# Will this change to a Trainium2 kernel pass its check?

The kernel runs 4 model parts in a row (lintf, samvit, mingru, tinystar) on the 8 cores of one Trainium2 chip. It is written with Tile and Bass and kept as a source tree under src/, which a build step joins into one file. The check builds it, runs it in the instruction-level simulator with the race detector on, and compares the outputs with a reference. The source before the change passes.

## The change

~~~diff
--- a/src/common/consts.py
+++ b/src/common/consts.py
@@ -1,3 +1,5 @@
+from src.common import mm
+from src.common.arena import bank
 from src.common.kit import BF, F32, OP, P
 PLAN = [
     ("const", "ident", [P, P], BF),
@@ -7,11 +9,15 @@
     ("const", "eps5", [P, 1], F32),
     ("const", "eps6", [P, 1], F32),
 ]
+def warm(k, s, n, b, after=(), cols=512):
+    row = k.t["ones"][:, 0:1].broadcast_to([P, cols])
+    mm.chain(s.pe, ((bank(k, b, [P, cols]), k.t["ones"][:], row) for _ in range(n)), after=after)
+    s.holds(k.t["ones"], k.banks[b])
 def make(k, s):
     ident, swap, ones, ones_bd = (k.t[n] for n in ("ident", "swap", "ones", "ones_bd"))
     a = s.pool.memset(ident[:], 0.0)
     a = s.pool.affine_select(ident[:], ident[:], [[-1, P]], OP.not_equal, 1.0, base=0, channel_multiplier=1, after=[a])
-    s.dve.memset(ones[:], 1.0)
+    first = s.dve.memset(ones[:], 1.0)
     s.dve.memset(k.t["eps5"][:], 1e-5)
     s.dve.memset(k.t["eps6"][:], 1e-6)
     b = s.dve.memset(ones_bd[:], 0.0)
@@ -20,4 +26,5 @@
     s.dve.tensor_copy(swap[:, 0:64], ident[:, 64:128], after=[a])
     s.dve.tensor_copy(swap[:, 64:128], ident[:, 0:64])
     s.holds(ident, swap, ones, ones_bd, k.t["eps5"], k.t["eps6"])
+    return first
 
--- a/src/common/norm.py
+++ b/src/common/norm.py
@@ -6,12 +6,15 @@
 def inverse_root(k, s, out, var, scale, eps, after, last=()):
     m = s.act.activation(out, var, ACT.Ln, bias=k.t[eps][:], scale=scale, after=after, last=last)
     return s.act.activation(out, out, ACT.Exp, scale=-0.5, after=[m])
+def reciprocal(k, s, out, in_, eps, after, last=()):
+    m = s.act.activation(out, in_, ACT.Ln, bias=k.t[eps][:] if eps else 0.0, after=after, last=last)
+    return s.act.activation(out, out, ACT.Exp, scale=-1.0, after=[m])
 def affine(s, who, out, in_, g, b, after):
     if who == "act":
         return s.act.activation(out, in_, ACT.Identity, bias=0.0 if b is None else b, scale=g, after=after)
     lane = s.dve if who == "dve" else s.pool
     return lane.tensor_scalar(out, in_, g, b, OP.mult, *([] if b is None else [OP.add]), after=after)
-def feature_norm(k, s, tag, x, xb, h, kts, width, eps, gain, shift, banks, after, share=("dve", "act")):
+def feature_norm(k, s, tag, x, xb, h, kts, width, eps, gain, shift, banks, after, share=("dve", "act", "pool")):
     _, nd, n = x.shape
     sq, t, rstd = k.t[f"{tag}_sq"], k.t[f"{tag}_t"], k.t[f"{tag}_rstd"]
     src, m = x, after[0]
--- a/src/common/rank0.py
+++ b/src/common/rank0.py
@@ -13,17 +13,22 @@
             chips[arm.logical // CORES] = chips.get(arm.logical // CORES, 0) + peer(arm).peer_dma_mask.bit_count()
     assert len(set(chips.values())) == 1, chips
     return sends * chips.popitem()[1]
-def send(k, name, pieces):
+def send(k, name, out, pieces):
+    gather = k.gathers[name]
     for arm in k.tc.SwitchCoreId([POOL], n=128):
         rank = arm.logical % CORES
-        if rank:
-            to = peer(arm)
-            for dst, src in pieces(rank):
-                k.cc.remote_dma(dst, src, remote_sem=k.cc_sem[name], pid=to.peer_pid, routing_id=to.peer_routing_id, dma_engine_mask=to.peer_dma_mask)
-def store(k, name, gather, sends, own, others):
+        to = peer(arm)
+        for at, src in pieces:
+            rows = slice(at(rank), at(rank) + src.shape[0])
+            if rank == 0:
+                k.pool.dma_start(out=out[rows, :], in_=src)
+            else:
+                k.cc.remote_dma(gather[rows, :], src, remote_sem=k.cc_sem[name], pid=to.peer_pid, routing_id=to.peer_routing_id, dma_engine_mask=to.peer_dma_mask)
+def store(k, name, out, pieces):
+    gather = k.gathers[name]
     for arm in k.tc.SwitchCoreId([POOL, SP], n=128):
         if arm.logical % CORES == 0:
-            k.cc.wait_inc(k.cc_sem[name], increments(sends), acquire=[gather[:, :]])
-            for dst, src in (*own, *others):
-                k.sp.dma_start(out=dst, in_=src)
+            k.cc.wait_inc(k.cc_sem[name], increments(len(pieces)), acquire=[gather[:, :]])
+            for at, _ in pieces:
+                k.sp.dma_start(out=out[at(1) : at(8), :], in_=gather[at(1) : at(8), :])
 
--- a/src/common/section.py
+++ b/src/common/section.py
@@ -26,6 +26,7 @@
         self.done, self.held = {}, []
         self.lanes = [Lane(n, getattr(k, n), k.sems[n], self.done) for n in NAMES]
         self.pe, self.act, self.dve, self.pool = self.lanes
+        self.sp = Lane("sp", k.sp, None, self.done)
     def holds(self, *tensors):
         self.held += [t[:] for t in tensors]
     def close(self):
--- a/src/common/vectors.py
+++ b/src/common/vectors.py
@@ -2,8 +2,8 @@
 from src.common.arena import bank
 from src.common.kit import BF, F32, P
 ROWS = {
-    "lintf": (("lintf_g_a", 4), ("lintf_b_a", 4), ("lintf_b_k", 4), ("lintf_b_v", 4), ("lintf_b_q", 4), ("lintf_b_o", 4),
-              ("lintf_g_m", 4), ("lintf_b_m", 4), ("lintf_b_mup", 16), ("lintf_b_mdown", 4)),
+    "first": (("lintf_g_a", 4), ("lintf_b_a", 4), ("lintf_b_k", 4), ("lintf_b_v", 4)),
+    "lintf": (("lintf_b_q", 4), ("lintf_b_o", 4), ("lintf_g_m", 4), ("lintf_b_m", 4), ("lintf_b_mup", 16), ("lintf_b_mdown", 4)),
     "samvit": (("samvit_g_a", 6), ("samvit_b_a", 6), ("samvit_b_q", 6), ("samvit_b_k", 6), ("samvit_b_v", 6), ("samvit_b_o", 6),
                ("samvit_g_m", 6), ("samvit_b_m", 6), ("samvit_b_up", 12), ("samvit_b_down", 6)),
     "mingru": (("mingru_g_a", 4), ("mingru_b_u", 1), ("mingru_b_f", 1), ("mingru_b_o", 4), ("mingru_g_m", 4)),
--- a/src/lintf/config.py
+++ b/src/lintf/config.py
@@ -3,5 +3,5 @@
 KT = 4
 HT = 16
 EPS = "eps5"
-DEN_EPS = 1e-6
+DEN_EPS = "eps6"
 
--- a/src/lintf/mix.py
+++ b/src/lintf/mix.py
@@ -1,4 +1,4 @@
-from src.common import mm
+from src.common import mm, norm
 from src.common.arena import bank
 from src.common.kit import OP, P
 from src.lintf import plan
@@ -21,9 +21,8 @@
     m = mm.chain(s.pe, [(den, k.t["ones_bd"][:], qk[:].rearrange("p a b -> p (a b)"))], after=[m])
     n = mm.chain(s.pe, ((num[:, i, :], k.t["lin_sbd"][:, i, :], q[:, i, cols]) for i in range(KT)), after=[top, low])
     flat = r[:].rearrange("p a b -> p (a b)")
-    m = s.dve.tensor_scalar_add(flat, den, DEN_EPS, after=[m], last=[k.banks[b["den"]]])
-    m = s.dve.reciprocal(flat, flat, after=[m])
+    m = norm.reciprocal(k, s, flat, den, DEN_EPS, [m], last=[k.banks[b["den"]]])
     m = s.dve.tensor_tensor(mix[:], num, r[:], OP.mult, after=[m, n], last=[k.banks[b["num"]]])
-    s.holds(q, qk, r, k.t["lin_sbd"], k.t["lin_ksum"], k.t["ones_bd"])
+    s.holds(q, qk, r, k.t["lin_sbd"], k.t["lin_ksum"], k.t["ones_bd"], k.t[DEN_EPS])
     return m
 
--- a/src/lintf/norm_in.py
+++ b/src/lintf/norm_in.py
@@ -3,11 +3,13 @@
 from src.common.kit import BF, OP, P
 from src.lintf import plan
 from src.lintf.config import EPS, KT
-def run(k, s):
-    x, st, mv, rs, xn, h = (k.t["lin_" + n] for n in ("x", "st", "mv", "rs", "xn", "h"))
+def stats(k, s):
+    x, st, mv, rs = (k.t["lin_" + n] for n in ("x", "st", "mv", "rs"))
     a = s.dve.bn_stats(st[:], x[:])
     a = s.dve.bn_aggr(mv[:], st[:], after=[a])
-    m = norm.inverse_root(k, s, rs[:], mv[:, 1:2], 1.0, EPS, [a])
+    return norm.inverse_root(k, s, rs[:], mv[:, 1:2], 1.0, EPS, [a])
+def run(k, s, m):
+    x, st, mv, rs, xn, h = (k.t["lin_" + n] for n in ("x", "st", "mv", "rs", "xn", "h"))
     ready = []
     for g in range(2):
         at = slice(g * 256, g * 256 + 256)
@@ -18,7 +20,7 @@
             j = 2 * g + i
             g_, b_ = vectors.column(k, "lintf_g_a", j), vectors.column(k, "lintf_b_a", j)
             ready.append(norm.affine(s, ("dve", "act")[g], h[:, j, :], tp[:, i, :], g_, b_, [b]))
-    s.holds(x, st, mv, rs, xn, h, *(k.banks[b] for b in plan.TP), k.t["ident"], k.t["cols_lintf"], k.t[EPS])
+    s.holds(x, st, mv, rs, xn, h, *(k.banks[b] for b in plan.TP), k.t["ident"], k.t["cols_first"], k.t[EPS])
     assert len(ready) == KT
     return ready
 
--- a/src/lintf/state.py
+++ b/src/lintf/state.py
@@ -28,5 +28,5 @@
         copy(part[0:64, at, 0:64], sp[0:64, :, 0:64], after=[m])
         copy(part[64:128, at, 0:64], sp[64:128, :, 64:128])
         copy(part[:, at, 64:65], sp[:, :, 128:129])
-    s.holds(k.t["lin_h"], kk, v, part, tmp, k.t["vec_lintf"], k.t["ident"], k.slot_of["lin_wk"], *(k.banks[b] for b in (plan.K, plan.V, *plan.STATE)))
+    s.holds(k.t["lin_h"], kk, v, part, tmp, k.t["vec_first"], k.t["ident"], k.slot_of["lin_wk"], *(k.banks[b] for b in (plan.K, plan.V, *plan.STATE)))
 
--- a/src/mingru/stats.py
+++ b/src/mingru/stats.py
@@ -6,8 +6,8 @@
 def fold_gain(k, s):
     w = k.w["min_w3"]
     for kt in range(KT):
-        s.pool.tensor_scalar(w[:, kt], w[:, kt], vectors.column(k, "mingru_g_a", kt), None, OP.mult)
-    s.pool.tensor_scalar(k.t["min_halfb"][:], vectors.column(k, "mingru_b_f"), 1.5, 0.5, OP.add, OP.mult)
+        s.dve.tensor_scalar(w[:, kt], w[:, kt], vectors.column(k, "mingru_g_a", kt), None, OP.mult)
+    s.dve.tensor_scalar(k.t["min_halfb"][:], vectors.column(k, "mingru_b_f"), 1.5, 0.5, OP.add, OP.mult)
     s.holds(k.slot_of["min_w3"], k.t["min_halfb"], k.t["cols_mingru"])
 def roots(k, s):
     y, sq, rs = k.t["sam_y"], k.t["min_ssq"], k.t["min_srs"]
--- a/src/outputs.py
+++ b/src/outputs.py
@@ -14,14 +14,8 @@
         return [(lambda r: r * FIRST, rows[0:FIRST]), (lambda r: 8 * FIRST + r * LAST, rows[FIRST:])]
     return [(lambda r: r * 12, k.t["tin_rows"][:])]
 def send(k, name, which=None):
-    gather = k.gathers[name]
-    chosen = parts(k, name) if which is None else [parts(k, name)[which]]
-    rank0.send(k, name, lambda r: [(gather[at(r) : at(r) + rows.shape[0], :], rows) for at, rows in chosen])
+    pieces = parts(k, name)
+    rank0.send(k, name, k.outs[int(name[1])], pieces if which is None else [pieces[which]])
 def store(k, name):
-    out, gather, own, others = k.outs[int(name[1])], k.gathers[name], [], []
-    for at, rows in parts(k, name):
-        n = rows.shape[0]
-        own.append((out[at(0) : at(0) + n, :], rows))
-        others.append((out[at(1) : at(8), :], gather[at(1) : at(8), :]))
-    rank0.store(k, name, gather, len(own), own, others)
+    rank0.store(k, name, k.outs[int(name[1])], parts(k, name))
 
--- a/src/samvit/attention.py
+++ b/src/samvit/attention.py
@@ -1,4 +1,4 @@
-from src.common import mm
+from src.common import mm, norm
 from src.common.arena import bank
 from src.common.kit import ACT, BF, OP, P, X
 from src.samvit import plan
@@ -31,7 +31,7 @@
         md = mm.chain(s.pe, [(den[a : a + 64], k.t["ones"][:, a : a + 64], pt[:, :, a : a + 64])], after=flat)
     for a in (0, 64):
         m = mm.chain(s.pe, ((out[a : a + 64, i, :], v[:, 128 * i + a : 128 * i + a + 64], pt[:, i, a : a + 64]) for i in range(KT)))
-    md = s.dve.reciprocal(rinv[:], den, after=[md], last=[k.banks[plan.DEN]])
+    md = norm.reciprocal(k, s, rinv[:], den, None, [md], last=[k.banks[plan.DEN]])
     m = s.dve.tensor_tensor(mix[:], out, rinv[:], OP.mult, after=[m, md], last=[k.banks[plan.MIX]])
     s.holds(*(k.t["sam_" + n] for n in ("q", "k", "v", "pb", "mx", "p", "pt", "rinv", "rev")), k.t["ident"], k.t["ones"])
     return m
--- a/src/samvit/bias.py
+++ b/src/samvit/bias.py
@@ -1,8 +1,8 @@
 from concourse.bass import AP
 from src.common.kit import OP, P
-def load(k, queue):
+def load(k, queue, pid):
     pb, table = k.t["sam_pb"], k.ins["samvit_pos_bias"][:, :].tensor
-    odd = k.pid % 2
+    odd = pid % 2
     for a in range(2):
         for other in range(2):
             at = a * 1023 + (512 - odd * 128 if other else 448)
--- a/src/schedule.py
+++ b/src/schedule.py
@@ -30,30 +30,38 @@
         k = Kit(tc, ins, outs)
         es.enter_context(arena.placed(k, PLANS, SLOTS))
         k.gathers = outputs.gathers(k)
-        k.pid = k.nc.partition_id()
         es.enter_context(exchange.opened(k, k.gathers))
         es.enter_context(tc.manual_schedule())
         stream = Stream(k)
-        loads = iter([*lin_loads.loads(ins), *sam_loads.loads(ins), *min_loads.loads(ins), *tin_loads.loads(ins)])
+        loads = [*lin_loads.loads(ins), *sam_loads.loads(ins), *min_loads.loads(ins), *tin_loads.loads(ins)]
+        loads.insert(16, tin_loads.past(ins, "k"))
+        loads.insert(22, tin_loads.past(ins, "v"))
+        loads = iter(loads)
         take = lambda n: stream.run(next(loads) for _ in range(n))
         setup.first(k)
+        take(3)
+        vectors.load(k, "samvit", k.sp)
+        take(7)
+        vectors.load(k, "mingru", k.sp)
+        vectors.load(k, "tinystar", k.sp)
         take(6)
         setup.zeros(k)
-        setup.later(k)
-        take(10)
         lintf(k, take)
         samvit(k, take)
         mingru(k, take)
         tinystar(k, take)
 def lintf(k, take):
     with section(k, "lin_in") as s:
-        state.run(k, s, norm_in.run(k, s))
-    take(1)
+        stats = norm_in.stats(k, s)
+        vectors.columns(k, s, "first", 7)
+        state.run(k, s, norm_in.run(k, s, stats))
     exchange.all_gather(k, "state", k.t["lin_parts"][:], k.t["lin_part"][:].rearrange("p a b -> p (a b)"), "R p c -> S p R c")
     with section(k, "lin_q") as s:
         query.run(k, s)
-    with section(k, "sam_cols") as s:
-        vectors.columns(k, s, "samvit", 7)
+        consts.warm(k, s, 8, 1)
+    for name, b in (("lintf", 2), ("samvit", 3)):
+        with section(k, f"cols_{name}") as s:
+            vectors.columns(k, s, name, b)
     with section(k, "lin_state") as s:
         marks = mix.state(k, s)
         xf, ready = lin_second.attend(k, s, 1, mix.mixed(k, s, 1, *marks))
@@ -85,11 +93,9 @@
     exchange.pair_swap(k, "hidden_in", [(k.t["sam_hh"][:, 1], k.t["sam_hh"][:, 0])])
     lintf_first_half(k, 1)
     outputs.send(k, "y0", 0)
-    take(4)
+    take(2)
     with section(k, "sam_mlp") as s:
         sam_second.mlp(k, s)
-    take(4)
-    outputs.store(k, "y0")
     exchange.pair_swap(k, "sums", [(k.t["sam_recv"][:], k.t["sam_send"][:])])
     tables.use(k, "ln_exp")
     with section(k, "min_cols") as s:
@@ -98,7 +104,6 @@
         stats.fold_gain(k, s)
     with section(k, "sam_finish") as s:
         sam_second.finish(k, s)
-    take(1)
 def mingru(k, take):
     flat = "p a b -> p (a b)"
     exchange.all_gather(k, "x", k.t["min_x"][:], k.t["sam_y"][:, 0:4, :].rearrange(flat), "R p c -> S p R c")
@@ -114,15 +119,19 @@
     outputs.send(k, "y1")
     with section(k, "min_gates") as s:
         gates.run(k, s)
+    take(3)
+    outputs.store(k, "y0")
     tables.use(k, "ln_exp")
     exchange.all_to_all(k, "z", k.t["min_z"][:], k.t["min_zs"][:].rearrange(flat), "R p (S c) -> S p R c")
     with section(k, "min_own") as s:
         own.run(k, s)
     with section(k, "tin_turn") as s:
         tin_keys.turn(k, s, range(6))
+    with section(k, "min_second") as s:
+        marks = min_second.attend(k, s)
+        min_second.mlp(k, s, *marks)
+    take(5)
     outputs.store(k, "y1")
-    with section(k, "min_second") as s:
-        min_second.mlp(k, s, *min_second.attend(k, s))
     tables.use(k, "ln_exp")
 def tinystar(k, take):
     flat = "p a b -> p (a b)"
--- a/src/setup.py
+++ b/src/setup.py
@@ -4,28 +4,24 @@
 from src.samvit import bias as sam_bias
 from src.tinystar import keys as tin_keys
 def first(k):
-    x = k.t["lin_x"]
+    for name in vectors.ROWS:
+        k.dve.memset(k.t[f"vec_{name}"][:], 0.0)
+    vectors.load(k, "first", k.sp)
+    pid, x = k.act.partition_id(), k.t["lin_x"]
     for half in range(2):
-        k.sp.dma_start(out=x[half * 64 : half * 64 + 64, :], in_=k.ins["lintf_x"][ds(k.pid * 64 + half * 512, 64), :])
-    with section(k, "consts") as s:
-        consts.make(k, s)
-    k.pool.memset(k.t["vec_lintf"][:], 0.0)
+        k.act.dma_start(out=x[half * 64 : half * 64 + 64, :], in_=k.ins["lintf_x"][ds(pid * 64 + half * 512, 64), :])
     vectors.load(k, "lintf", k.act)
     tables.use(k, "ln_exp")
-    k.pool.memset(k.t["lin_v"][:, :, 128:129], 1.0)
-    with section(k, "lin_cols") as s:
-        vectors.columns(k, s, "lintf", 7)
-    k.pool.memset(k.t["lin_sbd"][:], 0.0)
+    with section(k, "consts") as s:
+        consts.warm(k, s, 16, 0, [consts.make(k, s)])
+    k.dve.memset(k.t["lin_v"][:, :, 128:129], 1.0)
+    k.dve.memset(k.t["lin_sbd"][:], 0.0)
+    sam_bias.load(k, k.act, pid)
 def zeros(k):
-    for name in ("vec_samvit", "vec_mingru", "vec_tinystar", "sam_q"):
-        k.pool.memset(k.t[name][:], 0.0)
+    k.pool.memset(k.t["sam_q"][:], 0.0)
     with section(k, "reversal") as s:
         sam_bias.reversal(k, s)
     with section(k, "masks") as s:
         tin_keys.masks(k, s)
-def later(k):
-    vectors.load(k, "samvit", k.sp)
-    sam_bias.load(k, k.sp)
-    vectors.load(k, "mingru", k.sp)
-    vectors.load(k, "tinystar", k.sp)
+    k.pid = k.pool.partition_id()
 
--- a/src/tinystar/attention.py
+++ b/src/tinystar/attention.py
@@ -1,4 +1,4 @@
-from src.common import mm
+from src.common import mm, norm
 from src.common.arena import bank
 from src.common.kit import ACT, BF, OP, P, X
 from src.tinystar import plan
@@ -52,7 +52,7 @@
     mms += [(out[:, c * 24 : c * 24 + 24], tail[:, c, :], p[:, 5, c * 24 : c * 24 + 24], [ready[5]]) for c in range(PAIRS)]
     md = mm.chain(s.pe, ((den, k.t["ones"][:, 0:64], p[:, j, :], [ready[j]]) for j in range(7)))
     m = mm.chain(s.pe, mms + [(out, vn[:], p[:, 6, :], [new_value])])
-    md = s.dve.reciprocal(rinv[:], den, after=[md], last=[k.banks[plan.DEN]])
+    md = norm.reciprocal(k, s, rinv[:], den, None, [md], last=[k.banks[plan.DEN]])
     cut = lambda t, u: t[:, :].rearrange("p (b t u) -> p u t b", u=2, t=KT)[:, u]
     odd = s.dve.tensor_tensor(low[:], cut(out, 1), cut(rinv, 1), OP.mult, after=[m, md])
     even = s.dve.tensor_tensor(mix[0:64], cut(out, 0), cut(rinv, 0), OP.mult, last=[k.banks[plan.MIX]])
--- a/src/tinystar/loads.py
+++ b/src/tinystar/loads.py
@@ -3,10 +3,10 @@
     main = whole(past[:, 0, 0:640, :].rearrange("b (p j) e -> p b (j e)", j=5), 12, 320)
     tail = past[:, 0, 640:704, :].rearrange("(c a) p e -> a p c e", a=2)
     return main, ([(lambda v, a=a: v[a * 64 : a * 64 + 64], tail[a]) for a in range(2)], (6, 64))
+def past(ins, c):
+    main, tail = cache(ins[f"tinystar_{c}_past"])
+    return [(f"tin_{c}", main), (f"tin_{c}_tail", tail)]
 def loads(ins):
-    for c in "kv":
-        main, tail = cache(ins[f"tinystar_{c}_past"])
-        yield [(f"tin_{c}", main), (f"tin_{c}_tail", tail)]
     yield [("tin_wq", cols(ins["tinystar_w_q"]))]
     yield [("tin_wk", cols(ins["tinystar_w_k"])), ("tin_wv", cols(ins["tinystar_w_v"]))]
     yield [("tin_wo", cols(ins["tinystar_w_o"]))]
~~~

## Review

The change moves loads, vector tiles and stores between queues and engines. In what order do sections, loads and sends stand in lines 1 to 80 of src/schedule.py before the change?

~~~text
$ cat -n src/schedule.py | sed -n '1,80p'
1	from contextlib import ExitStack
2	from src import outputs, setup
3	from src.common import arena, consts, exchange, rows, tables, vectors
4	from src.common.kit import Kit
5	from src.common.section import section
6	from src.common.stream import Stream
7	from src.lintf import loads as lin_loads
8	from src.lintf import mix, norm_in, query, state
9	from src.lintf import plan as lin_plan
10	from src.lintf import second as lin_second
11	from src.mingru import gates, own, stats
12	from src.mingru import loads as min_loads
13	from src.mingru import plan as min_plan
14	from src.mingru import second as min_second
15	from src.samvit import attention as sam_attention
16	from src.samvit import loads as sam_loads
17	from src.samvit import plan as sam_plan
18	from src.samvit import project_in
19	from src.samvit import second as sam_second
20	from src.tinystar import attention as tin_attention
21	from src.tinystar import keys as tin_keys
22	from src.tinystar import loads as tin_loads
23	from src.tinystar import plan as tin_plan
24	from src.tinystar import queries
25	from src.tinystar import second as tin_second
26	SLOTS = 16
27	PLANS = (consts.PLAN, vectors.PLAN, lin_plan.TENSORS, sam_plan.TENSORS, min_plan.TENSORS, tin_plan.TENSORS)
28	def run(tc, ins, outs):
29	    with ExitStack() as es:
30	        k = Kit(tc, ins, outs)
31	        es.enter_context(arena.placed(k, PLANS, SLOTS))
32	        k.gathers = outputs.gathers(k)
33	        k.pid = k.nc.partition_id()
34	        es.enter_context(exchange.opened(k, k.gathers))
35	        es.enter_context(tc.manual_schedule())
36	        stream = Stream(k)
37	        loads = iter([*lin_loads.loads(ins), *sam_loads.loads(ins), *min_loads.loads(ins), *tin_loads.loads(ins)])
38	        take = lambda n: stream.run(next(loads) for _ in range(n))
39	        setup.first(k)
40	        take(6)
41	        setup.zeros(k)
42	        setup.later(k)
43	        take(10)
44	        lintf(k, take)
45	        samvit(k, take)
46	        mingru(k, take)
47	        tinystar(k, take)
48	def lintf(k, take):
49	    with section(k, "lin_in") as s:
50	        state.run(k, s, norm_in.run(k, s))
51	    take(1)
52	    exchange.all_gather(k, "state", k.t["lin_parts"][:], k.t["lin_part"][:].rearrange("p a b -> p (a b)"), "R p c -> S p R c")
53	    with section(k, "lin_q") as s:
54	        query.run(k, s)
55	    with section(k, "sam_cols") as s:
56	        vectors.columns(k, s, "samvit", 7)
57	    with section(k, "lin_state") as s:
58	        marks = mix.state(k, s)
59	        xf, ready = lin_second.attend(k, s, 1, mix.mixed(k, s, 1, *marks))
60	        tables.use(k, "gelu")
61	        lin_second.mlp(k, s, 1, xf, ready)
62	    tables.use(k, "ln_exp")
63	def lintf_first_half(k, part, marks=None):
64	    if part == 0:
65	        with section(k, "lin_attend0") as s:
66	            return lin_second.attend(k, s, 0, mix.mixed(k, s, 0, None, None, None))
67	    with section(k, "lin_mlp0") as s:
68	        m = lin_second.mlp(k, s, 0, None, [None] * 4)
69	        rows.to_rows(k, s, k.t["lin_y0"], k.t["lin_rows0"][:], lin_plan.REST[0]["rows"], [m])
70	        s.holds(k.t["lin_rows0"], k.t["ident"])
71	def samvit(k, take):
72	    with section(k, "sam_kv") as s:
73	        project_in.keys_values(k, s)
74	    exchange.pair_swap(k, "kv", [(k.t["sam_k"][:, 1], k.t["sam_k"][:, 0]), (k.t["sam_v"][64:128, :], k.t["sam_v"][0:64, :])])
75	    with section(k, "sam_q") as s:
76	        project_in.queries(k, s)
77	        rows.to_rows(k, s, k.t["lin_y1"], k.t["lin_rows1"][:], lin_plan.REST[1]["rows"])
78	        s.holds(k.t["lin_rows1"], k.t["lin_y1"])
79	    outputs.send(k, "y0", 1)
80	    lintf_first_half(k, 0)
~~~

The second half of src/schedule.py is needed too. Where do the stores of y0 and y1 and the gathers stand in lines 80 to 150?

~~~text
$ cat -n src/schedule.py | sed -n '80,150p'
80	    lintf_first_half(k, 0)
81	    take(1)
82	    with section(k, "sam_attention") as s:
83	        sam_second.attend(k, s, sam_attention.run(k, s))
84	    tables.use(k, "gelu")
85	    exchange.pair_swap(k, "hidden_in", [(k.t["sam_hh"][:, 1], k.t["sam_hh"][:, 0])])
86	    lintf_first_half(k, 1)
87	    outputs.send(k, "y0", 0)
88	    take(4)
89	    with section(k, "sam_mlp") as s:
90	        sam_second.mlp(k, s)
91	    take(4)
92	    outputs.store(k, "y0")
93	    exchange.pair_swap(k, "sums", [(k.t["sam_recv"][:], k.t["sam_send"][:])])
94	    tables.use(k, "ln_exp")
95	    with section(k, "min_cols") as s:
96	        vectors.columns(k, s, "mingru", 0)
97	    with section(k, "min_gain") as s:
98	        stats.fold_gain(k, s)
99	    with section(k, "sam_finish") as s:
100	        sam_second.finish(k, s)
101	    take(1)
102	def mingru(k, take):
103	    flat = "p a b -> p (a b)"
104	    exchange.all_gather(k, "x", k.t["min_x"][:], k.t["sam_y"][:, 0:4, :].rearrange(flat), "R p c -> S p R c")
105	    with section(k, "min_roots") as s:
106	        stats.roots(k, s)
107	    tables.use(k, "silu")
108	    exchange.all_gather(k, "roots", k.t["min_r"][:], k.t["min_srs"][:], "R p c -> S p R c")
109	    with section(k, "sam_rows") as s:
110	        rows.to_rows(k, s, k.t["sam_y"], k.t["sam_rows"][:], sam_plan.ROWS)
111	        s.holds(k.t["sam_y"], k.t["sam_rows"], k.t["ident"])
112	    with section(k, "tin_cols") as s:
113	        vectors.columns(k, s, "tinystar", 1)
114	    outputs.send(k, "y1")
115	    with section(k, "min_gates") as s:
116	        gates.run(k, s)
117	    tables.use(k, "ln_exp")
118	    exchange.all_to_all(k, "z", k.t["min_z"][:], k.t["min_zs"][:].rearrange(flat), "R p (S c) -> S p R c")
119	    with section(k, "min_own") as s:
120	        own.run(k, s)
121	    with section(k, "tin_turn") as s:
122	        tin_keys.turn(k, s, range(6))
123	    outputs.store(k, "y1")
124	    with section(k, "min_second") as s:
125	        min_second.mlp(k, s, *min_second.attend(k, s))
126	    tables.use(k, "ln_exp")
127	def tinystar(k, take):
128	    flat = "p a b -> p (a b)"
129	    with section(k, "tin_attention") as s:
130	        ready = queries.normed(k, s)
131	        q = queries.spread_heads(k, s, ready)
132	        mk, mv = queries.new_key_value(k, s)
133	        p = tin_attention.probabilities(k, s, tin_attention.maxima(k, s, q, mk))
134	        tin_second.attend(k, s, tin_attention.values(k, s, p, mv))
135	    tables.use(k, "gelu")
136	    exchange.all_gather(k, "step", k.t["tin_hh"][:], k.t["tin_hn"][:].rearrange(flat), "R p c -> S p R c")
137	    with section(k, "min_rows") as s:
138	        rows.to_rows(k, s, k.t["min_y"], k.t["min_rows"][:], min_plan.ROWS)
139	        s.holds(k.t["min_y"], k.t["min_rows"], k.t["ident"])
140	    outputs.send(k, "y2")
141	    with section(k, "tin_mlp") as s:
142	        tin_second.mlp(k, s)
143	    exchange.all_to_all(k, "step_sums", k.t["tin_parts"][:], k.t["tin_part"][:].rearrange(flat), "R p (S c) -> S p R c")
144	    outputs.store(k, "y2")
145	    with section(k, "tin_finish") as s:
146	        m = tin_second.finish(k, s)
147	        rows.to_rows(k, s, k.t["tin_y"], k.t["tin_rows"][:], tin_plan.ROWS, [m])
148	        s.holds(k.t["tin_rows"])
149	    outputs.send(k, "y3")
150	    outputs.store(k, "y3")
~~~

SLOTS is 16 at line 26 of src/schedule.py. The diff reorders the weight loads and splits the vector loads around them. How does src/common/stream.py place loads into slots and on which queue?

~~~text
$ cat -n src/common/stream.py | sed -n '1,37p'
1	from math import prod
2	from src.common.arena import SLOT
3	from src.common.kit import P
4	PATTERNS = {1: ("p (a) -> p a",), 2: ("p (a b) -> p a b",), 3: ("p (a b c) -> p a b c",)}
5	def whole(src, *shape):
6	    return [(lambda v: v, src)], shape
7	def cols(w, lo=0, hi=None):
8	    hi = w.shape[1] if hi is None else hi
9	    return whole(w[:, lo:hi].rearrange("(k p) n -> p k n", p=P), w.shape[0] // P, hi - lo)
10	def rows(w, lo, hi):
11	    return whole(w[lo * P : hi * P, :].rearrange("(k p) n -> p k n", p=P), hi - lo, w.shape[1])
12	def side_by_side(*ws):
13	    kk, n = ws[0].shape
14	    pieces = [(lambda v, i=i: v[:, :, i, :], w[:, :].rearrange("(k p) n -> p k n", p=P)) for i, w in enumerate(ws)]
15	    return pieces, (kk // P, len(ws), n)
16	class Stream:
17	    def __init__(self, k):
18	        self.k, self.next = k, 0
19	        self.sems = [k.tc.alloc_semaphore(f"slot{i}") for i in range(len(k.slots))]
20	    def load(self, group):
21	        k, i = self.k, self.next % len(self.k.slots)
22	        slot, at, n, done = k.slots[i], 0, 0, {}
23	        with k.tc.tile_critical(name=f"load{self.next}", done=done):
24	            for name, (pieces, shape) in group:
25	                size = prod(shape)
26	                view = slot[:, at : at + size].rearrange(*PATTERNS[len(shape)], **dict(zip("abc", shape)))
27	                for select, src in pieces:
28	                    k.sp.dma_start(out=select(view), in_=src).then_inc(self.sems[i], 16)
29	                    n += 16
30	                k.w[name], k.slot_of[name] = view, slot
31	                at += size
32	            assert at <= SLOT, group
33	            done[(self.sems[i], n)] = [slot[:]]
34	        self.next += 1
35	    def run(self, groups):
36	        for group in groups:
37	            self.load(group)
~~~

The diff splits the row group lintf into first and lintf. How does src/common/vectors.py load the rows, find a column and size the tiles?

~~~text
$ cat -n src/common/vectors.py | sed -n '1,38p'
1	from src.common import mm
2	from src.common.arena import bank
3	from src.common.kit import BF, F32, P
4	ROWS = {
5	    "lintf": (("lintf_g_a", 4), ("lintf_b_a", 4), ("lintf_b_k", 4), ("lintf_b_v", 4), ("lintf_b_q", 4), ("lintf_b_o", 4),
6	              ("lintf_g_m", 4), ("lintf_b_m", 4), ("lintf_b_mup", 16), ("lintf_b_mdown", 4)),
7	    "samvit": (("samvit_g_a", 6), ("samvit_b_a", 6), ("samvit_b_q", 6), ("samvit_b_k", 6), ("samvit_b_v", 6), ("samvit_b_o", 6),
8	               ("samvit_g_m", 6), ("samvit_b_m", 6), ("samvit_b_up", 12), ("samvit_b_down", 6)),
9	    "mingru": (("mingru_g_a", 4), ("mingru_b_u", 1), ("mingru_b_f", 1), ("mingru_b_o", 4), ("mingru_g_m", 4)),
10	    "tinystar": (("tinystar_g_a", 6), ("tinystar_b_a", 6), ("tinystar_b_q", 6), ("tinystar_b_kv", 1), ("tinystar_b_o", 6),
11	                 ("tinystar_g_m", 6), ("tinystar_b_m", 6), ("tinystar_b_up", 3), ("tinystar_b_down", 6)),
12	}
13	PLACE = {name: (layer, sum(n for _, n in rows[:i])) for layer, rows in ROWS.items() for i, (name, _) in enumerate(rows)}
14	def load(k, layer, queue):
15	    vec = k.t[f"vec_{layer}"]
16	    for name, n in ROWS[layer]:
17	        at = PLACE[name][1]
18	        if name == "tinystar_b_kv":
19	            queue.dma_start(out=vec[at : at + 1, 0:64], in_=k.ins["tinystar_b_k"][None, :])
20	            queue.dma_start(out=vec[at : at + 1, 64:128], in_=k.ins["tinystar_b_v"][None, :])
21	        else:
22	            queue.dma_start(out=vec[at : at + n, :], in_=k.ins[name].rearrange("(c n) -> c n", n=P))
23	def column(k, name, chunk=0):
24	    layer, at = PLACE[name]
25	    return k.t[f"cols_{layer}"][:, at + chunk : at + chunk + 1]
26	def bias_mm(k, out, name, chunk, n):
27	    layer, at = PLACE[name]
28	    return out, k.t[f"vec_{layer}"][:], k.t["ident"][:, at + chunk : at + chunk + 1].broadcast_to([P, n])
29	def bias_row_mm(k, out, name, chunk, m):
30	    layer, at = PLACE[name]
31	    return out, k.t["ident"][:, at + chunk : at + chunk + 1].broadcast_to([P, m]), k.t[f"vec_{layer}"][:]
32	PLAN = [("const", f"vec_{layer}", [P, P], BF) for layer in ROWS] + [("const", f"cols_{layer}", [P, 80], F32) for layer in ROWS]
33	def columns(k, s, layer, b):
34	    tp = bank(k, b, [P, P], BF)
35	    m = mm.transposes(s.pe, [(tp, k.t[f"vec_{layer}"][:])], k.t["ident"][:])
36	    cols = k.t[f"cols_{layer}"]
37	    s.dve.tensor_copy(cols[:], tp[:, 0:80], after=[m])
38	    s.holds(k.t[f"vec_{layer}"], cols, k.t["ident"], k.banks[b])
~~~

Hazards opened so far: cols_lintf is now written after lin_q; warm writes bank 1 in lin_q; rank 0 calls peer; slot reuse; SBUF size; Pool in feature_norm. Does src/lintf/query.py read cols_lintf, and which bank does it use?

~~~text
$ cat -n src/lintf/query.py | sed -n '1,15p'
1	from src.common import mm, vectors
2	from src.common.arena import bank
3	from src.common.kit import P
4	from src.lintf import plan
5	from src.lintf.config import KT
6	from src.lintf.state import elu1
7	def run(k, s):
8	    h, wq, q = k.t["lin_h"], k.w["lin_wq"], k.t["lin_q"]
9	    out = bank(k, plan.Q, [P, KT, P])
10	    mms = [vectors.bias_mm(k, out[:, m, :], "lintf_b_q", m, P) for m in range(KT)]
11	    mms += mm.features(lambda m: out[:, m, :], lambda kt, m: wq[:, kt, m * P : (m + 1) * P], lambda kt: h[:, kt, :], range(KT), range(KT))
12	    m = mm.chain(s.pe, mms)
13	    flat = "p a b -> p (a b)"
14	    elu1(k, s, q[:].rearrange(flat), out.rearrange(flat), k.t["lin_min"][:], [m])
15	    s.holds(h, q, k.t["lin_min"], k.t["vec_lintf"], k.t["ident"], k.slot_of["lin_wq"], k.banks[plan.Q])
~~~

query.py reads vec_lintf, not cols_lintf, and uses bank plan.Q. Slots are dealt in order of loading, modulo 16, so the order and number of load groups decide which slot each take overwrites. Which groups does src/samvit/loads.py yield, in what order?

~~~text
$ grep -rnE 'yield|return|for |\[\(|past|^def' src/samvit/loads.py
2:def loads(ins):
3:    for w in "kvq":
4:        yield [("sam_w" + w, cols(ins["samvit_w_" + w]))]
5:    yield [("sam_wo", cols(ins["samvit_w_o"]))]
6:    for i in range(2):
7:        yield [(f"sam_up{i}", cols(ins["samvit_w_up"], i * 768, i * 768 + 768))]
8:    for i in range(2):
9:        yield [(f"sam_down{i}", rows(ins["samvit_w_down"], i * 6, i * 6 + 6))]
~~~

The diff adds Pool to the default share of feature_norm. How does src/common/norm.py spread the work over share, and do the shared steps read PSUM?

~~~text
$ cat -n src/common/norm.py | sed -n '1,31p'
1	from src.common import mm, vectors
2	from src.common.arena import bank
3	from src.common.kit import ACT, OP, P
4	def spread(ap, n, m):
5	    return ap.unsqueeze(1).broadcast_to([P, n, m])
6	def inverse_root(k, s, out, var, scale, eps, after, last=()):
7	    m = s.act.activation(out, var, ACT.Ln, bias=k.t[eps][:], scale=scale, after=after, last=last)
8	    return s.act.activation(out, out, ACT.Exp, scale=-0.5, after=[m])
9	def affine(s, who, out, in_, g, b, after):
10	    if who == "act":
11	        return s.act.activation(out, in_, ACT.Identity, bias=0.0 if b is None else b, scale=g, after=after)
12	    lane = s.dve if who == "dve" else s.pool
13	    return lane.tensor_scalar(out, in_, g, b, OP.mult, *([] if b is None else [OP.add]), after=after)
14	def feature_norm(k, s, tag, x, xb, h, kts, width, eps, gain, shift, banks, after, share=("dve", "act")):
15	    _, nd, n = x.shape
16	    sq, t, rstd = k.t[f"{tag}_sq"], k.t[f"{tag}_t"], k.t[f"{tag}_rstd"]
17	    src, m = x, after[0]
18	    if shift is not None:
19	        tot = bank(k, banks[0], [P, n])
20	        m = mm.chain(s.pe, ((tot, k.t["ones"][:], xb[:, kt, :]) for kt in kts), after=[after[1]])
21	        src = k.t[f"{tag}_c"][:]
22	        m = s.dve.scalar_tensor_tensor(src, spread(tot, nd, n), -1.0 / width, x, OP.mult, OP.add, after=[m, after[0]], last=[k.banks[banks[0]]])
23	    m = s.act.activation(sq[:], src, ACT.Square, after=[m])
24	    var = bank(k, banks[1], [P, n])
25	    m = mm.chain(s.pe, ((var, k.t["ones"][:], sq[:, kt, :]) for kt in kts), after=[m], last=[sq])
26	    m = inverse_root(k, s, rstd[:], var, 1.0 / width, eps, [m], last=[k.banks[banks[1]]])
27	    m = s.dve.tensor_tensor(t[:], src, spread(rstd[:], nd, n), OP.mult, after=[m])
28	    return [
29	        affine(s, share[i % len(share)], h[:, i, :], t[:, kt, :], vectors.column(k, gain, i), None if shift is None else vectors.column(k, shift, i), [m])
30	        for i, kt in enumerate(kts)
31	    ]
~~~

samvit yields eight groups. How many groups does src/lintf/loads.py yield?

~~~text
$ cat -n src/lintf/loads.py | sed -n '1,8p'
1	from src.common.stream import cols, rows
2	def loads(ins):
3	    yield [("lin_wk", cols(ins["lintf_w_k"])), ("lin_wv", cols(ins["lintf_w_v"]))]
4	    yield [("lin_wq", cols(ins["lintf_w_q"])), ("lin_wo", cols(ins["lintf_w_o"]))]
5	    for i in range(2):
6	        yield [(f"lin_up{i}", cols(ins["lintf_w_mup"], i * 1024, i * 1024 + 1024))]
7	    for i in range(2):
8	        yield [(f"lin_down{i}", rows(ins["lintf_w_mdown"], i * 8, i * 8 + 8))]
~~~

Slot reuse needs the full list of groups, and samvit's are wk, wv, wq, wo, up0, up1, down0 and down1. Which groups does src/mingru/loads.py yield?

~~~text
$ cat -n src/mingru/loads.py | sed -n '1,9p'
1	from src.common.stream import cols, rows, side_by_side
2	def loads(ins):
3	    yield [("min_w3", side_by_side(*(ins["mingru_w_" + c] for c in "yuf")))]
4	    yield [("min_wo", rows(ins["mingru_w_o"], 0, 8))]
5	    for i in range(3):
6	        at = i * 512, i * 512 + 512
7	        yield [(f"min_gate{i}", cols(ins["mingru_w_mgate"], *at)), (f"min_up{i}", cols(ins["mingru_w_mup"], *at))]
8	    yield [("min_down0", rows(ins["mingru_w_mdown"], 0, 8))]
9	    yield [("min_down1", rows(ins["mingru_w_mdown"], 8, 12))]
~~~

The diff takes the two past groups out of tinystar's loads and inserts them at 16 and 22. How many groups remain in src/tinystar/loads.py?

~~~text
$ cat -n src/tinystar/loads.py | sed -n '1,13p'
1	from src.common.stream import cols, rows, whole
2	def cache(past):
3	    main = whole(past[:, 0, 0:640, :].rearrange("b (p j) e -> p b (j e)", j=5), 12, 320)
4	    tail = past[:, 0, 640:704, :].rearrange("(c a) p e -> a p c e", a=2)
5	    return main, ([(lambda v, a=a: v[a * 64 : a * 64 + 64], tail[a]) for a in range(2)], (6, 64))
6	def loads(ins):
7	    for c in "kv":
8	        main, tail = cache(ins[f"tinystar_{c}_past"])
9	        yield [(f"tin_{c}", main), (f"tin_{c}_tail", tail)]
10	    yield [("tin_wq", cols(ins["tinystar_w_q"]))]
11	    yield [("tin_wk", cols(ins["tinystar_w_k"])), ("tin_wv", cols(ins["tinystar_w_v"]))]
12	    yield [("tin_wo", cols(ins["tinystar_w_o"]))]
13	    yield [("tin_up0", cols(ins["tinystar_w_up"])), ("tin_down0", rows(ins["tinystar_w_down"], 0, 3))]
~~~

All 27 groups are covered by takes of 3, 7, 6, 1, 2, 3 and 5. norm_in.run now reads cols_first in the section that writes it. Which engine makes lin_xn before the transposes, so that ACT's affine waits past DVE's column copy?

~~~text
$ cat -n src/lintf/norm_in.py | sed -n '1,23p'
1	from src.common import mm, norm, vectors
2	from src.common.arena import bank
3	from src.common.kit import BF, OP, P
4	from src.lintf import plan
5	from src.lintf.config import EPS, KT
6	def run(k, s):
7	    x, st, mv, rs, xn, h = (k.t["lin_" + n] for n in ("x", "st", "mv", "rs", "xn", "h"))
8	    a = s.dve.bn_stats(st[:], x[:])
9	    a = s.dve.bn_aggr(mv[:], st[:], after=[a])
10	    m = norm.inverse_root(k, s, rs[:], mv[:, 1:2], 1.0, EPS, [a])
11	    ready = []
12	    for g in range(2):
13	        at = slice(g * 256, g * 256 + 256)
14	        a = s.dve.tensor_scalar(xn[:, at], x[:, at], mv[:, 0:1], rs[:], OP.subtract, OP.mult, after=[m])
15	        tp = bank(k, plan.TP[g], [P, 2, P], BF)
16	        b = mm.transposes(s.pe, ((tp[:, i, :], xn[:, (2 * g + i) * P : (2 * g + i + 1) * P]) for i in range(2)), k.t["ident"][:], after=[a])
17	        for i in range(2):
18	            j = 2 * g + i
19	            g_, b_ = vectors.column(k, "lintf_g_a", j), vectors.column(k, "lintf_b_a", j)
20	            ready.append(norm.affine(s, ("dve", "act")[g], h[:, j, :], tp[:, i, :], g_, b_, [b]))
21	    s.holds(x, st, mv, rs, xn, h, *(k.banks[b] for b in plan.TP), k.t["ident"], k.t["cols_lintf"], k.t[EPS])
22	    assert len(ready) == KT
23	    return ready
~~~

DVE makes xn behind the column copy, so ACT's affine is ordered. In keys_values Pool now writes some of sam_h, in the affine steps that end feature_norm. Do the projections in src/samvit/project_in.py wait for each part of ready?

~~~text
$ cat -n src/samvit/project_in.py | sed -n '1,25p'
1	from src.common import mm, norm, project, vectors
2	from src.common.arena import bank
3	from src.common.kit import P
4	from src.samvit import plan
5	from src.samvit.config import EPS, FOLD, KT, N, SCALE, WIDTH
6	def keys_values(k, s):
7	    y, h = k.t["lin_y1"], k.t["sam_h"]
8	    ready = norm.feature_norm(k, s, "sam_a", y[:], y[:], h, FOLD, WIDTH, EPS, "samvit_g_a", "samvit_b_a", plan.NORM_A, (None, None))
9	    k_all, v_all, wv = k.t["sam_k"], k.t["sam_v"], k.w["sam_wv"]
10	    out, m = project.project(k, s, plan.K, mm.column_blocks([k.w["sam_wk"]], KT), lambda kt: h[:, kt, :], KT, KT, N, "samvit_b_k", ready=lambda kt: [ready[kt]])
11	    s.act.copy(k_all[:, 0], out, after=[m], last=[k.banks[plan.K]])
12	    for g in range(2):
13	        b, at = plan.V[g], slice(g * 384, g * 384 + 384)
14	        out = bank(k, b, [N, 384])
15	        mms = [vectors.bias_row_mm(k, out[:, c * P : (c + 1) * P], "samvit_b_v", 3 * g + c, N) for c in range(3)]
16	        m = mm.chain(s.pe, mms + [(out, h[:, kt, :], wv[:, kt, at]) for kt in range(KT)])
17	        (s.dve.tensor_copy, s.act.copy)[g](v_all[0:N, at], out, after=[m])
18	    s.holds(y, h, k_all, v_all, *(k.t["sam_a_" + n] for n in ("sq", "c", "t", "rstd")), *(k.banks[b] for b in plan.V))
19	    s.holds(*(k.t[n] for n in ("ident", "ones", EPS, "vec_samvit", "cols_samvit")), k.slot_of["sam_wk"], k.slot_of["sam_wv"])
20	def queries(k, s):
21	    h, q = k.t["sam_h"], k.t["sam_q"]
22	    out, m = project.project(k, s, plan.Q, mm.column_blocks([k.w["sam_wq"]], KT), lambda kt: h[:, kt, :], KT, KT, N, "samvit_b_q")
23	    s.dve.tensor_scalar_mul(q[0:64, :, 0:64], out[0:64], SCALE, after=[m])
24	    s.act.mul(q[64:128, :, 64:128], out[64:128], SCALE, after=[m])
25	    s.holds(h, q, k.t["ident"], k.t["vec_samvit"], k.slot_of["sam_wq"], k.banks[plan.Q])
~~~

project gets ready in project_in.py line 10. Does the check bear out that the change passes?

## Verdict

1. The change splits the lintf vectors, reorders loads, moves work between engines, replaces reciprocal by Ln and Exp, adds warm matmuls and lets rank 0 write its rows from Pool.
2. Slots: 27 groups, takes of 3, 7, 6, 1, 2, 3 and 5. Groups 17 and 18 reuse slots 1 and 2 after lin_attend0 and lin_mlp0; past k is loaded before tin_turn; past v is 22, loaded before tin_attention. Closed.
3. Columns: query.py uses vec_lintf, and cols_lintf is made before lin_state. In lin_in, DVE copies cols_first, then makes xn; PE waits for xn and ACT for PE. Closed.
4. Banks: lin_q uses bank plan.Q, warm bank 1, columns banks 7, 2 and 3, all held.
5. Ln: the Ln runs stand under ln_exp, and the DVE product waits for ACT's mark. Closed as to order; the positive denominators are likely.
6. Pool in feature_norm: project waits for each ready in sam_kv. lin_second.mlp was not read to its chain: open, likely fine.
7. Outputs: rank 0 writes rows at(0), SP writes at(1) to at(8), so they are disjoint. The peer call on rank 0 remains open.
8. Memory: 576 bytes more per partition; the simulator's own limit was not found. The remote sends by Pool beside its local DMA remain open. The risk weighed most, slot reuse and late columns, comes out safe.

Forecast: passes.

## The check

~~~text
tile_stack_lintf_samvit_mingru_tinystar.py: 48 modules, 1360 lines
Relative error of output 0 in the simulator: 2.576e-03
Relative error of output 1 in the simulator: 3.557e-03
Relative error of output 2 in the simulator: 4.623e-03
Relative error of output 3 in the simulator: 5.170e-03
1 passed
~~~

## What the pass rests on

The changed kernel passed, with errors of 2.576e-03 to 5.170e-03. The Exp in norm.reciprocal now runs on ACT, ahead of DVE's product. Which waits stand on the rinv product in src/samvit/attention.py?

~~~text
$ cat -n src/samvit/attention.py | sed -n '17,37p'
17	        m = s.act.activation(p[:, j, :], out[:, i, :], ACT.Exp, bias=mx[:, j : j + 1], after=[m], last=[k.banks[plan.S[g]]] if i == PER - 1 else ())
18	    return m
19	def flipped(k, s, g, ready, copy):
20	    p, pt = k.t["sam_p"], k.t["sam_pt"]
21	    at = slice(PER * g, PER * g + PER)
22	    tp = bank(k, plan.PT[g], [P, PER, P], BF)
23	    m = mm.transposes(s.pe, ((tp[:, i, :], p[:, PER * g + i, :]) for i in range(PER)), k.t["ident"][:], after=[ready])
24	    return copy(pt[:, at, :], tp, after=[m], last=[k.banks[plan.PT[g]]])
25	def run(k, s):
26	    pt, v, rinv, mix = k.t["sam_pt"], k.t["sam_v"], k.t["sam_rinv"], k.t["sam_mix"]
27	    ready = [scores(k, s, g) for g in range(2)]
28	    flat = [flipped(k, s, 0, ready[0], s.dve.tensor_copy), flipped(k, s, 1, ready[1], s.act.copy)]
29	    out, den = bank(k, plan.MIX, [P, KT, N]), bank(k, plan.DEN, [P, KT, N])
30	    for a in (0, 64):
31	        md = mm.chain(s.pe, [(den[a : a + 64], k.t["ones"][:, a : a + 64], pt[:, :, a : a + 64])], after=flat)
32	    for a in (0, 64):
33	        m = mm.chain(s.pe, ((out[a : a + 64, i, :], v[:, 128 * i + a : 128 * i + a + 64], pt[:, i, a : a + 64]) for i in range(KT)))
34	    md = norm.reciprocal(k, s, rinv[:], den, None, [md], last=[k.banks[plan.DEN]])
35	    m = s.dve.tensor_tensor(mix[:], out, rinv[:], OP.mult, after=[m, md], last=[k.banks[plan.MIX]])
36	    s.holds(*(k.t["sam_" + n] for n in ("q", "k", "v", "pb", "mx", "p", "pt", "rinv", "rev")), k.t["ident"], k.t["ones"])
37	    return m
~~~

Line 35 of src/samvit/attention.py waits for m, PE's last chain, and for md, which line 34 now takes from norm.reciprocal on ACT. If md is dropped, does the check report the unordered read of sam_rinv?

The wait on md at line 35 of src/samvit/attention.py orders DVE's product behind ACT's Exp, which writes sam_rinv. Before the change DVE made the reciprocal itself, so md was DVE's own mark. The remaining mark m is PE's mixing chain, which does not wait for ACT's Ln or Exp. Without md nothing orders DVE's read of sam_rinv with ACT's two writes, so the race detector should name that tile, or the product should read it unwritten.

~~~diff
--- a/src/samvit/attention.py
+++ b/src/samvit/attention.py
@@ -32,7 +32,7 @@
     for a in (0, 64):
         m = mm.chain(s.pe, ((out[a : a + 64, i, :], v[:, 128 * i + a : 128 * i + a + 64], pt[:, i, a : a + 64]) for i in range(KT)))
     md = norm.reciprocal(k, s, rinv[:], den, None, [md], last=[k.banks[plan.DEN]])
-    m = s.dve.tensor_tensor(mix[:], out, rinv[:], OP.mult, after=[m, md], last=[k.banks[plan.MIX]])
+    m = s.dve.tensor_tensor(mix[:], out, rinv[:], OP.mult, after=[m], last=[k.banks[plan.MIX]])
     s.holds(*(k.t["sam_" + n] for n in ("q", "k", "v", "pb", "mx", "p", "pt", "rinv", "rev")), k.t["ident"], k.t["ones"])
     return m
 
~~~

The build should go through and the simulator should stop with a data race on sam_rinv, likely between an ACT activation and the DVE tensor_tensor of line 35 in sam_attention.

~~~text
tile_stack_lintf_samvit_mingru_tinystar.py: 48 modules, 1360 lines
E   concourse.bass_interp.WorkerRaceCondition: Worker process crashed during simulation: 4 (exit code 1), 5 (exit code 1), 6 (exit code 1), 7 (exit code 1)
E   Worker 4 raised bass_rust.RaceCondition: Single-core race (core 3)
E   READ(timed_kernel/sam_rinv_149) without proper synchronization with prior op WRITE(timed_kernel/sam_rinv_149) which is Activation instruction #56, but this READ is only synchronized with Activation instructions through #55.
E   Prior Instruction I-1532 : ACT Activation wait:S[lane_pe]>=39 out=[dt.float32@timed_kernel/sam_rinv_149_set:[[384, 128], [1, 384]]] in=[dt.float32@bank0_set:[[512, 128], [1, 384]], 0, 1, 0] func=ActivationFunctionType.Ln  update:S[lane_act]++1 layer=timed_kernel
E   Current Instruction I-1536 : DVE TensorTensor wait:S[lane_pe]>=41 out=[dt.bfloat16@timed_kernel/sam_mix_151_set:[[384, 128], [1, 384]]] in=[dt.float32@bank1_set:[[512, 128], [1, 384]], dt.float32@timed_kernel/sam_rinv_149_set:[[384, 128], [1, 384]]] op=AluOpType.mult  update:S[lane_dve]++1 layer=timed_kernel
E   Prior WRITE AP: PhysicalAccessPattern(ap=[[384, 128], [1, 384]], offset=0, dtype=dt.float32, dynamic_ap_info=None, memref='timed_kernel/sam_rinv_149', memsetref='timed_kernel/sam_rinv_149_set', shape_register=None, bass_ap=None)
E   Current READ AP: PhysicalAccessPattern(ap=[[384, 128], [1, 384]], offset=0, dtype=dt.float32, dynamic_ap_info=None, memref='timed_kernel/sam_rinv_149', memsetref='timed_kernel/sam_rinv_149_set', shape_register=None, bass_ap=None)
E   Shadow view of prior WRITE:759
E   Shadow view of current READ:759
E   Prior Instruction Traceback:
E     File "test_sim_stack_lintf_samvit_mingru_tinystar.py", line 1161, in test_tile_stack_lintf_samvit_mingru_tinystar
E       _rtest()
E     File "test_sim_stack_lintf_samvit_mingru_tinystar.py", line 867, in test_tile_stack_lintf_samvit_mingru_tinystar
E       _ret = tile_stack_lintf_samvit_mingru_tinystar_kernel(tc, ins, outs)
E     File "src/main.py:6, in tile_stack_lintf_samvit_mingru_tinystar_kernel
E       schedule__run(tc, ins, outs)
E     File "src/schedule.py:50, in schedule__run
E       schedule__samvit(k, take)
E     File "src/schedule.py:91, in schedule__samvit
E       samvit_second__attend(k, s, samvit_attention__run(k, s))
E     File "src/samvit/attention.py:34, in samvit_attention__run
E       md = common_norm__reciprocal(k, s, rinv[:], den, None, [md], last=[k.banks[samvit_plan__DEN]])
E     File "src/common/norm.py:10, in common_norm__reciprocal
E       m = s.act.activation(out, in_, common_kit__ACT.Ln, bias=k.t[eps][:] if eps else 0.0, after=after, last=last)
E     File "src/common/section.py:22, in counted
E       return self.count(call(*args, **kw), last)
E   Current Instruction Traceback:
E     File "test_sim_stack_lintf_samvit_mingru_tinystar.py", line 1161, in test_tile_stack_lintf_samvit_mingru_tinystar
E       _rtest()
E     File "test_sim_stack_lintf_samvit_mingru_tinystar.py", line 867, in test_tile_stack_lintf_samvit_mingru_tinystar
E       _ret = tile_stack_lintf_samvit_mingru_tinystar_kernel(tc, ins, outs)
E     File "src/main.py:6, in tile_stack_lintf_samvit_mingru_tinystar_kernel
E       schedule__run(tc, ins, outs)
E     File "src/schedule.py:50, in schedule__run
E       schedule__samvit(k, take)
E     File "src/schedule.py:91, in schedule__samvit
E       samvit_second__attend(k, s, samvit_attention__run(k, s))
E     File "src/samvit/attention.py:35, in samvit_attention__run
E       m = s.dve.tensor_tensor(mix[:], out, rinv[:], common_kit__OP.mult, after=[m], last=[k.banks[samvit_plan__MIX]])
E     File "src/common/section.py:22, in counted
E       return self.count(call(*args, **kw), last)
E   caused by RuntimeError: in instruction I-1536: OpDebugInfo(OpDebugInfoData { op_name: None, tensorizer_id: None, filename: Some("tile_stack_lintf_samvit_mingru_tinystar.py"), lineno: Some(40), bass_funcname: Some("common_section__Lane.__getattr__.<locals>.counted"), kernel_name: Some("test_tile_stack_lintf_samvit_mingru_tinystar:timed_kernel"), 
E   (The other workers' errors are in this exception's `raised`, and on stderr.)
1 failed
~~~

## Why

In src/samvit/attention.py the change moves the writes of sam_rinv from a DVE reciprocal to ACT's Ln and Exp in norm.reciprocal. Line 35's DVE product keeps after=[m, md], and md is now the mark of ACT's Exp. With md removed, the run failed with RaceCondition on core 3: the product read sam_rinv while synchronized with Activation instructions only through #55, and Ln, the prior write, was #56. With md kept, the changed kernel passed. The runs isolate this one wait; the slot order, the columns, the output rows and Pool's share in feature_norm were not tested alone. In these sources the product held when it waited for the mark of the last write to sam_rinv, by DVE before the change and by ACT after it, and failed on the ACT version when that mark was dropped.

Read before the verdict: src/schedule.py:1-80, src/schedule.py:80-150, src/common/stream.py:1-37, src/common/vectors.py:1-38, src/lintf/query.py:1-15, src/common/norm.py:1-31, src/lintf/loads.py:1-8, src/mingru/loads.py:1-9, src/tinystar/loads.py:1-13, src/lintf/norm_in.py:1-23, src/samvit/project_in.py:1-25.
